# Will this change to a Trainium2 kernel pass its check?

The kernel runs 3 model parts in a row (sdxl, openelm, qwen317) on the 8 cores of one Trainium2 chip. It is written with Tile and Bass and kept as a source tree under src/, which a build step joins into one file. The check builds it, runs it in the instruction-level simulator with the race detector on, and compares the outputs with a reference. The source before the change passes.

## The change

~~~diff
--- a/src/common/exchange.py
+++ b/src/common/exchange.py
@@ -8,17 +8,21 @@
     for dst, src, kind, pattern, sizes in sends:
         inc += cc.remote_dma_broadcast_einops(dst, src, remote_sem=recv, sizes=sizes or None, **{kind: pattern})
     cc.wait_inc(recv, inc, acquire=acquire, block_collective=block)
-def mark(k, cc, sem, delay):
-    cc.remote_sem_update_broadcast(sem, signals=TO_THE_HBM_SIBLING)
-    cc.wait_inc(sem, 1, block_collective=True)
+def mark(k, delay=1, pair=None):
+    if pair:
+        cc, sem = pair
+        cc.remote_sem_update_broadcast(sem, signals=TO_THE_HBM_SIBLING)
+        cc.wait_inc(sem, 1, block_collective=True)
     with section(k, "mark") as s:
         for _ in range(delay):
             s.pool.wait(s.pool, s.pool.did(s.pool.eng.memset(k.t["mark"][:], 0.0)))
         s.finished(s.pool, "mark")
 @contextmanager
-def around(k, groups, stream=None):
-    received = [ap for _, acquire in groups for ap in acquire]
-    with k.tc.collective(replica_groups=ALL, shared_outs=received, sems=len(groups), stream=stream) as cc:
+def around(k, groups, stream=None, output=None):
+    received = [ap for _, acquire in groups for ap in acquire] + ([output[0][:]] if output else [])
+    with k.tc.collective(replica_groups=ALL, shared_outs=received, sems=len(groups) + bool(output), stream=stream) as cc:
+        if output:
+            to_rank_zero(k, cc, [(cc.sems[-1], *output)])
         left = list(zip(cc.sems, groups))
         def send_next():
             recv, (sends, acquire) = left.pop(0)
@@ -31,12 +35,12 @@
         gather(k, cc, cc.sems[1:], pairs, delay)
         if output:
             to_rank_zero(k, cc, [(cc.sems[0], *output)])
-def gather(k, cc, sems, pairs, delay=0):
+def gather(k, cc, sems, pairs, delay=0, block=True):
     counts = [cc.remote_dma_broadcast_einops(dst, src, remote_sem=recv, repeat="R p f -> S p R f") for recv, (dst, src) in zip(sems, pairs)]
     if delay:
-        mark(k, cc, sems[-1], delay)
+        mark(k, delay, (cc, sems[-1]))
     for recv, count, (dst, _) in zip(sems, counts, pairs):
-        cc.wait_inc(recv, count, acquire=[dst], block_collective=True)
+        cc.wait_inc(recv, count, acquire=[dst], block_collective=block)
 def to_rank_zero(k, cc, sends, own=True):
     for rank, arm in arms(k):
         if rank:
--- a/src/common/fold.py
+++ b/src/common/fold.py
@@ -22,8 +22,7 @@
                                      start=first and i == steps[0], stop=last and i == steps[-1])
         counts.append(pe.did(inst))
     return counts
-PIECES = ((0, 2), (2, 5))
-def layer_norm(s, pair, n, gain, bias, xg, xn, st, small, stage, eps, ahead=None, beside=None):
+def layer_norm(s, pair, n, gain, bias, xg, xn, cuts, st, small, stage, eps, ahead=None, beside=None):
     k, pe, act, dve = s.k, s.pe, s.act, s.dve
     bn, mom, tot = st[:, 0:12].rearrange("p (a b) -> p a b", b=6), st[:, 12:14], st[:, 14:18]
     ahead() if ahead else warm(s, 2, stage)
@@ -52,15 +51,15 @@
     dve.wait(dve, dve.did(dve.eng.scalar_tensor_tensor(out=halves(xg[:]), in0=pair[:, :, 0:320], scalar=tot[:, 0:1], in1=halves(gain), op0=Alu.subtract, op1=Alu.mult)))
     beat(s, dve, stage)
     dve.wait(act, a)
-    pieces = [slice(128 * a, 128 * b) for a, b in PIECES]
+    pieces = [slice(128 * a, 128 * b) for a, b in cuts]
     return [dve.did(dve.eng.scalar_tensor_tensor(out=xn[:, c], in0=xg[:, c], scalar=r, in1=bias[:, c], op0=Alu.mult, op1=Alu.add)) for c in pieces]
-def turn(s, xn, ready, outs, banks):
+def turn(s, xn, ready, cuts, outs, banks):
     pe, done = s.pe, []
-    for (a, b), bank, n, lane, out in zip(PIECES, banks, ready, (s.act, s.dve), outs):
+    for (a, b), bank, n, lane, out in zip(cuts, banks, ready, (s.act, s.dve, s.act), outs):
         ps = bank.bitcast(BF16)[:, 0:128 * (b - a)].rearrange("p (j n) -> p j n", j=b - a)
         pe.wait(*n)
         for j in range(a, b):
             inst = pe.eng.transpose(ps[:, j - a, :], xn[:, 128 * j:128 * j + 128], s.k.t["ident"][:, :])
-        done.append(lane.take(pe, pe.did(inst), out, ps.rearrange("p j (c n) -> p j c n", c=2)))
+        done.append((lane, lane.take(pe, pe.did(inst), out, ps.rearrange("p j (c n) -> p j c n", c=2))))
     return done
 
--- a/src/common/outputs.py
+++ b/src/common/outputs.py
@@ -3,9 +3,10 @@
 def own(s, dst, src):
     s.pool.did(s.pool.eng.tensor_copy(dst[:, 0, :], src[:]))
     s.finished(s.pool, dst, src)
-def store(k, rows, last):
-    for rank, _ in arms(k, mybir.EngineType.SP, mybir.EngineType.Activation):
+def store(k, rows, last=False):
+    queues = (k.sp, k.act) if last else (k.sp,)
+    for rank, _ in arms(k, mybir.EngineType.SP, *[mybir.EngineType.Activation] * last):
         if not rank:
-            for i, (out, src) in enumerate(rows + last):
-                (k.act if i > len(rows) else k.sp).dma_start(out=out, in_=src)
+            for i, (out, src) in enumerate(rows):
+                queues[i % len(queues)].dma_start(out=out, in_=src)
 
--- a/src/common/quarter.py
+++ b/src/common/quarter.py
@@ -14,7 +14,7 @@
     width, t = ps.shape[-1], s.k.t
     ss, r, xb = st[:, 0:1], st[:, 1:2], t["rows_bf"][:, 0:width]
     act.wait(pe, n)
-    warm(s, 2, stage)
+    warm(s, 1, stage)
     squares = act.did(act.eng.activation(t["squares"][:, 0:width], ps, Act.Square, accum_out=ss))
     pe.wait(act, squares)
     act.wait(pe, pe.did(pe.eng.matmul(small[:, 0:1], t["pair4"][:, :], ss, start=True, stop=True)))
@@ -24,7 +24,6 @@
     act.wait(act, act.did(act.eng.activation(r, small[:, 0:1], Act.Ln, scale=1.0 / (4 * width), bias=k.eps[eps])))
     beat(s, act, stage)
     dve.wait(act, act.did(act.eng.activation(r, r, Act.Exp, scale=-0.5)))
-    beat(s, act, stage)
     pe.wait(dve, dve.did(dve.eng.tensor_scalar(out=t["diag"][:], in0=t["ident"][:, :], scalar1=r, scalar2=None, op0=Alu.mult)))
     blocks = width // 128
     v = bank[:, 0:width].rearrange("p (j n) -> p j n", j=blocks)
--- a/src/openelm/attn.py
+++ b/src/openelm/attn.py
@@ -1,7 +1,7 @@
 from src.common.arena import BF16
 from src.common.order import section
 from src.common.softmax import divide, exponentials, minus_max
-from src.common.warm import paced, warm
+from src.common.warm import warm
 from src.openelm.config import KEY_HEADS, TOKENS
 from src.openelm.rows import norm_turn
 def attend(s):
@@ -57,19 +57,20 @@
     return pe.did(project(2))
 def sums(t):
     return t.bank("e_attn", "sums")[:, 0:384]
+def start(s):
+    t = s.k.t
+    s.pe.eng.matmul(sums(t), t["identf"][:, :], t["resid"][:, 0:384], start=True, stop=False)
 def run(k):
     t = k.t
     with section(k, "openelm_attn") as s:
         s.early(s.act, t["ste"][:, 20:21], t["e_P"][:, 0, 0:1])
         s.early(s.dve, t["ste"][:, 16:17])
-        s.pe.eng.matmul(sums(t), t["identf"][:, :], t["resid"][:, 0:384], start=True, stop=False)
         warm(s, 2, "e_attn")
-        paced(s, 2, "e_attn")
         n = attend(s)
         counts = norm_turn(s, sums(t), n, [t["e_hSa"][:], t["e_hSb"][:, 0:4, :], t["e_hSb"][:, 4:8, :]], "openelm_g_m", t.bank("e_attn", "small"), t.bank("e_attn", "rows_turned"), "e_attn")
         s.ready(s.dve, counts[0], t["e_hSa"])
         s.ready(s.dve, counts[2], t["e_hSb"])
-        s.finished(s.pe, *(t[x] for x in ("e_qT", "kvR", "ident", "identf", "pair4", "e_mask", "e_v", "e_P", "e_PT", "e_mT", "e_wo", "resid", "rows_bf", "diag", "ste")), *k.pair)
+        s.finished(s.pe, *(t[x] for x in ("e_qT", "kvR", "ident", "pair4", "e_mask", "e_v", "e_P", "e_PT", "e_mT", "e_wo", "rows_bf", "diag", "ste")), *k.pair)
         s.finished(s.act, *(t[x] for x in ("e_P", "ste", "e_PT", "e_mT", "squares", "epsc")), *k.pair)
         s.finished(s.dve, *(t[x] for x in ("e_v", "e_P", "e_PT", "e_mT", "rows_bf", "diag", "ident", "ste", "vecs1", "resid")), *k.pair)
 
--- a/src/openelm/ffn.py
+++ b/src/openelm/ffn.py
@@ -1,10 +1,11 @@
 from src.common.banks import Banks
-from src.common.exchange import all_gather, around, pieces_to_owners
+from src.common.exchange import around, pieces_to_owners
 from src.common.kernel import Act
 from src.common.matmul import gated, partial_sums
 from src.common.order import section
 from src.common.warm import paced, warm
 from src.openelm.config import KT, ROWS, SENT, TOKENS
+from src.qwen317 import rows as intake
 def up(s, banks):
     t, last, first = s.k.t, len(ROWS) - 1, SENT[0]
     pieces_ = [t[f"e_hR{c}"][:].rearrange("p r (i m t) -> p i m r t", i=n, m=2) for c, n in zip("ab", SENT)]
@@ -34,30 +35,29 @@
     t = k.t
     with section(k, "openelm_ffn") as s:
         s.act.eng.preload_act_table(Act.Silu)
-        warm(s, 6, "e_ffn")
-        paced(s, 6, "e_ffn")
+        intake.start(s)
+        warm(s, 3, "e_ffn")
+        paced(s, 5, "e_ffn")
         s.dve.did(s.dve.eng.memset(t["e_hid"][64:128, len(ROWS) - 1, :], 0.0))
         banks = Banks(s, "e_ffn")
         ready = up(s, banks)
         partial_sums(s, banks, lambda a, m: t["e_hid"][:, a, 128 * m:128 * m + 128], lambda a: t["e_wdn"][:, a, :], range(len(ROWS)), ready,
                      pieces(t), (s.act, s.dve, s.act))
-        s.finished(s.pe, "ident", "e_hRa", "e_hRb", "e_wg", "e_wu", "e_wdn", "e_hid")
+        s.finished(s.pe, "ident", "identf", "resid", "e_hRa", "e_hRb", "e_wg", "e_wu", "e_wdn", "e_hid")
         s.finished(s.act, "e_sil", *k.pair)
         s.finished(s.dve, "e_sil", "e_hid", *k.pair)
-def gather(k):
-    all_gather(k, [(k.t["e_hR" + x][:], k.t["e_hS" + x][:].rearrange("p k n -> p (k n)")) for x in "ab"])
+def rows(k):
+    return [(k.t["e_hR" + x][:], k.t["e_hS" + x][:].rearrange("p k n -> p (k n)")) for x in "ab"]
 def exchange(k):
     t = k.t
-    return around(k, pieces_to_owners([(t["e_rsRa"], [(0, t["e_rsS0"])]), (t["e_rsRb"], [(0, t["e_rsS1a"]), (768, t["e_rsS1b"])])]), stream="sums")
-class Total:
-    def __init__(self, s):
-        t = s.k.t
-        self.s, self.p = s, t.bank("q_intake", "sums")[:, 0:384]
-        s.pe.eng.matmul(self.p, t["identf"][:, :], t["resid"][:, 0:384], start=True, stop=False)
-    def take(self):
-        t, pe = self.s.k.t, self.s.pe
-        for m, name in enumerate(("e_rsRa", "e_rsRb")):
-            for q in range(4):
-                inst = pe.eng.matmul(self.p[32 * q:32 * q + 32, :], t["sumE"][:, m].rearrange("p e t -> p (e t)"), t[name][:, 384 * q:384 * q + 384], start=False, stop=m == 1)
-        return self.s.act.take(pe, pe.did(inst), t["y1"][:], self.p)
+    return around(k, pieces_to_owners([(t["e_rsRa"], [(0, t["e_rsS0"])]), (t["e_rsRb"], [(0, t["e_rsS1a"]), (768, t["e_rsS1b"])])]), stream="sums",
+                  output=(t["y0R"], t["y0"]))
+def total(s):
+    t, pe = s.k.t, s.pe
+    p = t.bank("q_intake", "sums")[:, 0:384]
+    pe.eng.matmul(p, t["identf"][:, :], t["resid"][:, 0:384], start=True, stop=False)
+    for m, name in enumerate(("e_rsRa", "e_rsRb")):
+        for q in range(4):
+            inst = pe.eng.matmul(p[32 * q:32 * q + 32, :], t["sumE"][:, m].rearrange("p e t -> p (e t)"), t[name][:, 384 * q:384 * q + 384], start=False, stop=m == 1)
+    return s.act.take(pe, pe.did(inst), t["y1"][:], p)
 
--- a/src/openelm/hand_over.py
+++ b/src/openelm/hand_over.py
@@ -1,6 +1,6 @@
 from src.common.order import section
 from src.common.outputs import own
-from src.openelm import qkv
+from src.openelm import attn, qkv
 from src.openelm.rows import Intake
 from src.sdxl import ffn
 from src.common.warm import paced, warm
@@ -23,7 +23,10 @@
         y0.take()
         kv, q = qkv.project(s, ready)
         qkv.keys(s, kv)
-        qkv.queries(s, q)
+        def next_sums():
+            s.pe.wait(s.dve)
+            attn.start(s)
+        qkv.queries(s, q, next_sums)
         s.finished(s.pe, *(t[x] for x in ("ident", "identf", "pair4", "sumE", "sumO", "lanes7", "rows7", "rsRa", "rsRb", "resid", "rows_bf", "diag", "ste", "e_hT", "e_wq", "e_wkv", "e_rot")), *k.pair)
         s.finished(s.act, *(t[x] for x in ("y0", "hid", "squares", "ste", "epsc", "e_q5", "e_sq")), *k.pair)
         s.finished(s.dve, *(t[x] for x in ("y0", "hid", "rows_bf", "diag", "ident", "ste", "vecs1", "e_hT", "resid", "e_q5", "e_qr", "e_rot", "e_sq", "e_tmp", "e_tab", "e_qT")), *k.pair)
--- a/src/openelm/plan.py
+++ b/src/openelm/plan.py
@@ -4,7 +4,7 @@
              ("kv_turned", (1,), ("small",)), ("q_turned", (2,), ("turned",))],
     "e_attn": [("scores", (0, 1, 2), ()), ("spare", (5,), ()), ("turned", (3, 4, 5), ("spare",)), ("values", (6,), ()), ("sums", (7,), ()),
                ("mixed", (6, 0, 3), ("values", "scores", "turned")), ("small", (1,), ("scores",)), ("rows_turned", (2,), ("scores",))],
-    "e_ffn": [("spare", (7,), ()), ("ring", tuple(range(8)), ("spare",))],
+    "e_ffn": [("picked", (7,), ()), ("spare", (6,), ()), ("ring", tuple(range(7)), ("spare",))],
 }
 REGIONS = [
     ("e_wq", 25600, [128, 12, 768], BF16, "s_ag", "e_in"),
@@ -20,8 +20,8 @@
     ("e_iq", 211072, [128, 1], F32, "s_ag", "s_ffn"),
     ("e_ik", 206080, [128, 256], BF16, "s_ffn", "s_ffn"),
     ("kvR", 125952, [128, 8, 3, 32], BF16, "s_oproj", "e_attn"),
-    ("e_hRa", 150528, [128, 8, 128], BF16, "e_ag", "e_ffn"),
-    ("e_hRb", 152576, [128, 8, 256], BF16, "e_ag", "e_ffn"),
+    ("e_hRa", 127488, [128, 8, 128], BF16, "s_oproj", "e_ffn"),
+    ("e_hRb", 141312, [128, 8, 256], BF16, "s_oproj", "e_ffn"),
     ("e_rsRa", 156672, [128, 1536], BF16, "e_rs", "q_in"),
     ("e_rsRb", 159744, [128, 1536], BF16, "e_rs", "q_in"),
     ("y1R", 61440, [128, 8, 384], BF16, "e_ffn", "end"),
--- a/src/openelm/qkv.py
+++ b/src/openelm/qkv.py
@@ -1,6 +1,6 @@
 from src.common.arena import BF16
 from src.common.kernel import Act, Alu, AX
-from src.common.warm import beat, warm
+from src.common.warm import warm
 from src.openelm.config import EPS
 def project(s, ready):
     t, pe = s.k.t, s.pe
@@ -50,16 +50,17 @@
     m = pe.did(pe.eng.transpose(ps[:, 0:96], t["e_rot"][:, 4:6, :].rearrange("p a n -> p (a n)"), t["ident"][0:96, 0:96]))
     act.wait(pe, m)
     s.ready(act, act.did(act.eng.copy(t["e_kvS"][:], ps[:, 0:96])), t["e_kvS"])
-def queries(s, n):
+def queries(s, n, meanwhile):
     t, pe, act, dve, heads = s.k.t, s.pe, s.act, s.dve, Turn(s, slice(0, 4))
     p = t.pair_of("e_in", "products")[0:96, 0, 0:256]
     a = act.take(pe, n, t["e_q5"][:, 0:4, :], p)
     squares = act.did(act.eng.activation(heads.sq, p, Act.Square))
-    beat(s, act, "e_in", 2)
     dve.wait(act, a)
     turned = heads.products()
     dve.wait(act, squares)
     act.wait(dve, dve.did(dve.eng.tensor_reduce(out=heads.ss, in_=heads.sq, axis=AX.X, op=Alu.add)))
+    meanwhile()
+    warm(s, 2, "e_in")
     pe.wait(dve, heads.scale(turned, heads.rstd()))
     pq = t.bank("e_in", "q_turned")[0:64].bitcast(BF16)[:, 0:384].rearrange("p (g n) -> p g n", g=4)
     for g in range(4):
@@ -67,7 +68,6 @@
     dve.wait(pe, pe.did(inst))
     for j in range(3):
         dve.did(dve.eng.tensor_copy(t["e_qT"][:, j, :].rearrange("p (g e) -> p g e", g=4), pq[:, :, 32 * j:32 * j + 32]))
-    warm(s, 1, "e_in")
 def sends(k):
     t = k.t
     return [(t["kvR"][:].rearrange("p r j e -> p r (j e)"), t["e_kvS"][:], "repeat", "R p f -> S p R f", {})], [t["kvR"][:]]
--- a/src/qwen317/ffn.py
+++ b/src/qwen317/ffn.py
@@ -6,8 +6,6 @@
 from src.common.order import section
 from src.common.outputs import store
 from src.common.warm import paced, warm
-from src.openelm import hand_over
-from src.qwen317 import intake
 from src.qwen317.config import HALF, HIDDEN, KT
 def gains(s):
     t = s.k.t
@@ -83,8 +81,6 @@
     t = k.t
     with k.tc.collective(replica_groups=ALL, shared_outs=[t["q_rsR"][:], t["y2R"][:, 1:8, :]], sems=2) as cc:
         issue(cc, cc.sems[0], [to_owners(t["q_rsR"][:, 512 * n:512 * n + 512], t[f"q_rsS{n}"]) for n in range(4)], [t["q_rsR"][:]])
-        hand_over.own_out(k)
-        intake.own_out(k)
         total(k)
         to_rank_zero(k, cc, [(cc.sems[1], t["y2R"], t["y2R"][:, 0, :])], own=False)
 def total(k):
@@ -110,5 +106,5 @@
         s.finished(pe, k.pair[2], t["pickQ"], t["resid"], t["ident"], t["sumQ"], t["q_rsR"])
 def store_out(k):
     out = k.outs[2].rearrange("(r t) (q f) -> (t q) r f", r=8, q=4)
-    store(k, hand_over.rows_out(k) + intake.rows_out(k), [(out[32 * i:32 * i + 32], k.t["y2R"][32 * i:32 * i + 32]) for i in range(2)])
+    store(k, [(out[32 * i:32 * i + 32], k.t["y2R"][32 * i:32 * i + 32]) for i in range(2)], last=True)
 
--- a/src/qwen317/intake.py
+++ b/src/qwen317/intake.py
@@ -1,11 +1,10 @@
 from src.common.order import section
-from src.common.outputs import own
-from src.common.quarter import Picked, rms_turn
-from src.common.warm import paced, warm
-from src.openelm import ffn
+from src.common.outputs import own, store
+from src.common.quarter import rms_turn
+from src.common.warm import warm
+from src.openelm import ffn, hand_over
+from src.qwen317 import rows
 from src.qwen317.config import EPS
-PIECES = [(0, 0, 0, 0, 384), (0, 384, 1, 0, 128), (1, 0, 1, 128, 256), (1, 256, 2, 0, 256),
-          (2, 0, 2, 256, 128), (2, 128, 3, 0, 384), (3, 0, 0, 0, 384), (3, 384, 1, 0, 128)]
 def run(k):
     t = k.t
     with section(k, "openelm_to_qwen") as s:
@@ -14,28 +13,24 @@
         s.early(s.act, t["squares"][:, 0:1], t["ste"][:, 0:1])
         s.early(dve, t["rows_bf"][:, 0:1], t["diag"][:, 0:1])
         s.seal(s.act)
-        ps, y1 = t.bank("q_intake", "picked"), ffn.Total(s)
-        picked = Picked(s, ps, PIECES)
-        picked.add(lambda q: t["identf"][:, 32 * q:32 * q + 32], lambda q, f: t["resid"][:, f], first=True)
         warm(s, 2, "q_intake")
-        paced(s, 3, "q_intake")
-        n = picked.add(lambda q: t["sumE"][:, 0].rearrange("p e t -> p (e t)"), lambda q, f: t["e_rsRa"][:, 384 * q + f.start:384 * q + f.stop], last=True)
+        ps, n = rows.finish(s)
         v, m = rms_turn(s, ps, n, t["ste"], t.bank("q_intake", "small"), t.bank("q_intake", "turned"), EPS, "q_intake")
         out = t["q_hS"][:].rearrange("p (j q) n -> p j q n", j=4)
         dve.wait(pe, m)
         for j in range(4):
             n = dve.did(dve.eng.tensor_copy(out[:, j], v[:, j, 0:96].rearrange("p (q n) -> p q n", q=3)[:, :, 0:16]))
         s.ready(dve, n, t["q_hS"])
-        s.ready(s.act, y1.take(), t["y1"])
+        s.ready(s.act, ffn.total(s), t["y1"])
         dve.did(dve.eng.tensor_copy(t["resid"][:, 0:512], ps))
-        s.finished(pe, *(t[x] for x in ("e_rsRa", "e_rsRb", "identf", "ident", "sumE", "pair4", "resid", "rows_bf", "diag", "ste")), *k.pair[0:3])
-        s.finished(s.act, *(t[x] for x in ("squares", "ste", "epsc")), *k.pair[0:3])
-        s.finished(dve, *(t[x] for x in ("rows_bf", "diag", "ident", "ste", "resid")), *k.pair[0:3])
-def own_out(k):
+        s.finished(pe, *(t[x] for x in ("e_rsRa", "e_rsRb", "identf", "ident", "sumE", "pair4", "resid", "rows_bf", "diag", "ste")), *k.pair)
+        s.finished(s.act, *(t[x] for x in ("squares", "ste", "epsc")), *k.pair)
+        s.finished(dve, *(t[x] for x in ("rows_bf", "diag", "ident", "ste", "resid")), *k.pair)
+def store_out(k):
+    t = k.t
+    hand_over.own_out(k)
     with section(k, "own_y1") as s:
-        own(s, k.t["y1R"], k.t["y1"])
-def rows_out(k):
-    t = k.t
+        own(s, t["y1R"], t["y1"])
     out = k.outs[1].rearrange("(h r v) (q f) -> q h v r f", h=2, r=8, q=4)
-    return [(out[q, h], t["y1R"][32 * q + 16 * h:32 * q + 16 * h + 16]) for q in range(4) for h in range(2)]
+    store(k, hand_over.rows_out(k) + [(out[q, h], t["y1R"][32 * q + 16 * h:32 * q + 16 * h + 16]) for q in range(4) for h in range(2)])
 
--- a/src/qwen317/plan.py
+++ b/src/qwen317/plan.py
@@ -1,13 +1,13 @@
 from src.common.arena import F32, BF16
 BANKS = {
-    "q_intake": [("sums", (0,), ()), ("picked", (2,), ()), ("small", (3,), ()), ("turned", (4,), ()), ("spare", (5,), ())],
+    "q_intake": [("sums", (0,), ()), ("small", (3,), ()), ("turned", (4,), ()), ("spare", (5,), ())],
     "q_ffn": [("gated", (0, 1, 2, 3), ()), ("turned", (4, 5), ()), ("spare", (7,), ()), ("down", (6, 7, 0, 1), ("gated", "spare"))],
     "q_sum": [("sums", (2, 3), ()), ("spare", (4,), ())],
 }
 REGIONS = [
     *((f"q_wg{i}", 12288 * i, [128, 8, 768], BF16, "s_rs", "q_ffn") for i in range(2)),
     *((f"q_wu{i}", 24576 + 12288 * i, [128, 8, 768], BF16, "e_ag", "q_ffn") for i in range(2)),
-    *((f"q_wdn{a}", 105472 + 12288 * a, [128, 3, 2048], BF16, "e_ag", "q_ffn") for a in range(2)),
+    *((f"q_wdn{a}", 105472 + 12288 * a, [128, 3, 2048], BF16, "e_rs", "q_ffn") for a in range(2)),
     ("pickQ", 211136, [128, 64], F32, "s_ffn", "q_sum"),
     ("q_hR", 147456, [128, 8, 192], BF16, "q_ag", "q_ffn"),
     ("q_rsR", 156672, [128, 2048], BF16, "q_rs", "q_sum"),
--- /dev/null
+++ b/src/qwen317/rows.py
@@ -0,0 +1,12 @@
+from src.common.quarter import Picked
+PIECES = [(0, 0, 0, 0, 384), (0, 384, 1, 0, 128), (1, 0, 1, 128, 256), (1, 256, 2, 0, 256),
+          (2, 0, 2, 256, 128), (2, 128, 3, 0, 384), (3, 0, 0, 0, 384), (3, 384, 1, 0, 128)]
+def picked(s):
+    return Picked(s, s.k.t.bank("e_ffn", "picked"), PIECES)
+def start(s):
+    t = s.k.t
+    picked(s).add(lambda q: t["identf"][:, 32 * q:32 * q + 32], lambda q, f: t["resid"][:, f], first=True)
+def finish(s):
+    t, p = s.k.t, picked(s)
+    return p.ps, p.add(lambda q: t["sumE"][:, 0].rearrange("p e t -> p (e t)"), lambda q, f: t["e_rsRa"][:, 384 * q + f.start:384 * q + f.stop], last=True)
+
--- a/src/schedule.py
+++ b/src/schedule.py
@@ -37,7 +37,7 @@
         with cross.exchange(k) as exchange:
             rows.first(k)
             exchange.rows()
-            stream.go("gate1", "up0", got=["h2Ra", "h2Rb"])
+            stream.go("gate1", "up0", got=["h2Ra", "h2Rb"], behind=True)
             cross.run(k)
             exchange.sums()
             stream.go("up1", sent=["coS0", "coS1"], got=["coR0", "coR1"])
@@ -47,20 +47,20 @@
             stream.go("down0", "down1", "e_qkv", "e_wo0", "e_wo1", "e_gate", sent=["h3Sa"])
             ffn.run(k)
             exchange.hidden_sums()
-            stream.go("e_wo2", "e_up", *q("gate", 0, 1), sent=["rsS0", "rsS1", "rsS2", "rsS3a", "rsS3b"])
+            stream.go("e_wo2", "e_up", sent=["rsS0", "rsS1", "rsS2", "rsS3a", "rsS3b"])
             hand_over.run(k)
             exchange.keys()
-            exchange.output()
-        stream.go("e_down", *q("gate", 1, 3), sent=["e_kvS"])
-        e_attn.run(k)
-        e_ffn.gather(k)
-        stream.go(*q("gate", 3, 8), *q("up", 0, 3), sent=["e_hSa", "e_hSb"])
+            stream.go("e_down", *q("gate", 0, 2), sent=["e_kvS"])
+            e_attn.run(k)
+            exchange.next_gather()
         with e_ffn.exchange(k):
+            stream.go(*q("gate", 2, 8), *q("up", 0, 2), sent=["e_hSa", "e_hSb"])
             e_ffn.run(k)
-        stream.go(*q("up", 3, 7), sent=["e_rsS0", "e_rsS1a", "e_rsS1b"])
+        stream.go(*q("up", 2, 6), sent=["e_rsS0", "e_rsS1a", "e_rsS1b"])
         q_intake.run(k)
         q_ffn.gather(k)
-        stream.go(*q("up", 7, 8), *q("down", 0, 4), behind=True)
+        stream.go(*q("up", 6, 8), *q("down", 0, 4), behind=True)
+        q_intake.store_out(k)
         q_ffn.run(k)
         q_ffn.exchange(k)
         q_ffn.store_out(k)
--- a/src/sdxl/config.py
+++ b/src/sdxl/config.py
@@ -7,5 +7,6 @@
 BLOCKS = 5
 CKV = 160
 HIDDEN = 5
-ROWS_SENT = (0, 1, 5, 6), (2, 3, 4, 7, 8, 9)
+PAIR_CUTS, GATHER_CUTS = ((0, 3), (3, 5)), ((0, 1), (1, 3), (3, 5))
+PAIR_TILES, GATHER_TILES = ([[5 * c + j for c in range(2) for j in range(a, b)] for a, b in cuts] for cuts in (PAIR_CUTS, GATHER_CUTS))
 
--- a/src/sdxl/cross.py
+++ b/src/sdxl/cross.py
@@ -1,15 +1,15 @@
 from contextlib import contextmanager
 from src.common.arena import BF16
-from src.common.exchange import beside, gather, issue, to_rank_zero, to_sibling
-from src.common.fold import PIECES, project
+from src.common.exchange import beside, gather, issue, mark, to_sibling
+from src.common.fold import project
 from src.common.order import section
 from src.common.softmax import divide, exponentials, minus_max
 from src.common.warm import warm
-from src.openelm import qkv as e_qkv
+from src.openelm import ffn as e_ffn, qkv as e_qkv
 from src.sdxl import ffn
-from src.sdxl.config import BLOCKS, ROWS_SENT, SCALE
+from src.sdxl.config import BLOCKS, PAIR_CUTS, PAIR_TILES, SCALE
 GROUPS = ((0, 0, 3), (0, 3, 2), (1, 0, 3), (1, 3, 2))
-TILES = [kk for piece in ROWS_SENT for kk in piece]
+TILES = [kk for piece in PAIR_TILES for kk in piece]
 def turn_keys(s):
     t, pe, act = s.k.t, s.pe, s.act
     view = t.bank("rows", "keys_turned").bitcast(BF16).rearrange("p (k n) -> p k n", k=8)[:, 0:BLOCKS, :]
@@ -30,7 +30,7 @@
     def queries(self, g, lane):
         s, t, (side, first, n) = self.s, self.s.k.t, GROUPS[g]
         ps = t.bank("cross", "queries", g).rearrange("p (b n) -> p b n", b=8)
-        piece = lambda kk: next((x, kk % 5 - a) for x, (a, b) in zip("ab", PIECES) if a <= kk % 5 < b)
+        piece = lambda kk: next((x, kk % 5 - a) for x, (a, b) in zip("ab", PAIR_CUTS) if a <= kk % 5 < b)
         rows = lambda kk: t[("h2S", "h2R")[side] + piece(kk)[0]][:, kk // 5, piece(kk)[1], :]
         for b in range(n):
             for kk in TILES:
@@ -132,20 +132,21 @@
         self.k, self.cc = k, cc
     def rows(self):
         to_sibling(self.k, self.cc, self.cc.sems[0:1], [(self.k.t["h2R" + x], self.k.t["h2S" + x]) for x in "ab"])
+        mark(self.k)
     def sums(self):
         to_sibling(self.k, self.cc, self.cc.sems[1:2], [(self.k.t[f"coR{b}"], self.k.t[f"coS{b}"]) for b in range(2)])
     def gather(self):
-        gather(self.k, self.cc, self.cc.sems[2:4], ffn.rows(self.k))
+        gather(self.k, self.cc, self.cc.sems[2:5], ffn.rows(self.k))
     def hidden_sums(self):
-        for recv, (sends, acquire) in zip(self.cc.sems[4:6], ffn.sums(self.k)):
+        for recv, (sends, acquire) in zip(self.cc.sems[5:7], ffn.sums(self.k)):
             issue(self.cc, recv, sends, acquire)
     def keys(self):
-        issue(self.cc, self.cc.sems[6], *e_qkv.sends(self.k))
-    def output(self):
-        to_rank_zero(self.k, self.cc, [(self.cc.sems[7], self.k.t["y0R"], self.k.t["y0"])])
+        issue(self.cc, self.cc.sems[7], *e_qkv.sends(self.k))
+    def next_gather(self):
+        gather(self.k, self.cc, self.cc.sems[8:10], e_ffn.rows(self.k), block=False)
 @contextmanager
 def exchange(k):
-    names = "h2Ra", "h2Rb", "coR0", "coR1", "h3Ra", "h3Rb", "rsRa", "rsRb", "kvR", "y0R"
-    with beside(k, [k.t[n][:] for n in names], 8) as cc:
+    names = "h2Ra", "h2Rb", "coR0", "coR1", "h3Ra", "h3Rb", "h3Rc", "rsRa", "rsRb", "kvR", "e_hRa", "e_hRb"
+    with beside(k, [k.t[n][:] for n in names], 10) as cc:
         yield Exchange(k, cc)
 
--- a/src/sdxl/ffn.py
+++ b/src/sdxl/ffn.py
@@ -8,12 +8,12 @@
 from src.common.setup import ROWS7
 from src.common.warm import paced, warm
 from src.openelm import tables
-from src.sdxl.config import HIDDEN, ROWS_SENT
+from src.sdxl.config import GATHER_TILES, HIDDEN
 def pieces(t):
     return [(m, 0, t[f"rsS{m}"]) for m in range(3)] + [(3, 0, t["rsS3a"]), (3, 640, t["rsS3b"])]
 def up(s, banks):
     t, rows = s.k.t, {}
-    for name, tiles_ in zip(("h3Ra", "h3Rb"), ROWS_SENT):
+    for name, tiles_ in zip(("h3Ra", "h3Rb", "h3Rc"), GATHER_TILES):
         view = t[name][:].rearrange("p r (k m t) -> p k m r t", k=len(tiles_), m=4)
         rows |= {kk: view[:, i] for i, kk in enumerate(tiles_)}
     gates, ups, done, order = {}, {}, {-2: 0, -1: 0}, list(rows)
@@ -26,7 +26,7 @@
         if n:
             out[i] = q, ps, n
     ahead = 8 - HIDDEN
-    for steps in ROWS_SENT[:-1]:
+    for steps in GATHER_TILES[:-1]:
         for i in range(HIDDEN):
             product(gates, t["s_wg"], i, steps)
             if i < ahead:
@@ -35,9 +35,9 @@
         done[i] = gated(s, banks, gates[i], ups[i], t["gel"][:, i % 2, :], done[i - 2], t["hid"][:, i, :], Act.Gelu_apprx_tanh,
                         vec(s.k, "sdxl_b_gate", i), vec(s.k, "sdxl_b_up", i))
     for i in range(HIDDEN):
-        product(gates, t["s_wg"], i, ROWS_SENT[-1])
+        product(gates, t["s_wg"], i, GATHER_TILES[-1])
         if i < ahead:
-            product(ups, t["s_wu"], i, ROWS_SENT[-1])
+            product(ups, t["s_wu"], i, GATHER_TILES[-1])
             hidden(i)
     for i in range(ahead, HIDDEN):
         product(ups, t["s_wu"], i)
@@ -58,11 +58,11 @@
         ready = up(s, banks)
         partial_sums(s, banks, lambda i, m: t["hid"][:, i, 128 * m:128 * m + 128], lambda i: t["s_wdn"][:, i, :], range(HIDDEN), ready,
                      pieces(t), (s.dve, s.act, s.act))
-        s.finished(s.pe, "ident", "vstage1", "h3Ra", "h3Rb", "s_wg", "s_wu", "s_wdn", "hid")
+        s.finished(s.pe, "ident", "vstage1", "h3Ra", "h3Rb", "h3Rc", "s_wg", "s_wu", "s_wdn", "hid")
         s.finished(s.act, "gel", "vecs1", *k.pair)
         s.finished(s.dve, "gel", "hid", "vecs1", *k.pair)
 def rows(k):
-    return [(k.t["h3R" + x][:], k.t["h3S" + x][:].rearrange("p c j n -> p (c j n)")) for x in "ab"]
+    return [(k.t["h3R" + x][:], k.t["h3S" + x][:].rearrange("p c j n -> p (c j n)")) for x in "abc"]
 def sums(k):
     t = k.t
     return pieces_to_owners([(t["rsRa"], [(1280 * m, t[f"rsS{m}"]) for m in range(3)]), (t["rsRb"], [(0, t["rsS3a"]), (640, t["rsS3b"])])])
--- a/src/sdxl/loads.py
+++ b/src/sdxl/loads.py
@@ -15,8 +15,8 @@
         out["w" + n] = [(dst, dst[:, a:b, :], w[:, a:b, :]) for a, b in zip(cuts, cuts[1:])]
     for n in ("gate", "up"):
         dst, w = t["s_w" + n[0]], tiles(ins["sdxl_w_" + n])
-        for i in range(2):
-            out[f"{n}{i}"] = [(dst, dst[:, 5 * i:5 * i + 5, :], w[:, 5 * i:5 * i + 5, :])]
+        for i, (a, b) in enumerate(((0, 7), (7, 10))):
+            out[f"{n}{i}"] = [(dst, dst[:, a:b, :], w[:, a:b, :])]
     for i, load in enumerate(in_columns(t["s_wdn"], t["s_wdn"][:], tiles(ins["sdxl_w_down"]))):
         out[f"down{i}"] = [load]
     return out
--- a/src/sdxl/plan.py
+++ b/src/sdxl/plan.py
@@ -5,7 +5,7 @@
     "attn": [("scores", (0, 1), ()), ("turned", (2, 3), ()), ("mixed", (4, 4, 4), ()), ("spare", (7,), ()), ("product", (6,), ()),
              ("out0", (5, 7, 6), ("product", "spare")), ("out1", (0, 1, 3, 2), ("scores", "turned")), ("idle", (4,), ("mixed",))],
     "rows": [("sums", (0, 1), ()), ("spread", (2, 3, 4, 5), ()), ("small", (2,), ("spread",)),
-             ("turned", (3, 2), ("spread", "small")), ("keys_turned", (7,), ()), ("next", (4, 5), ("spread",)), ("spare", (6,), ())],
+             ("keys_turned", (7,), ()), ("turned", (3, 2, 7), ("spread", "small", "keys_turned")), ("next", (4, 5), ("spread",)), ("spare", (6,), ())],
     "cross": [("next", (4, 5), ()), ("queries", (6, 7, 6, 7), ()), ("scores", (0, 1, 2, 3), ()), ("spare", (7,), ("queries",)),
               ("turned", (0, 1, 2, 3), ("scores",)), ("mixed", (6, 7, 6, 7), ("queries", "spare")), ("theirs", (2, 3), ("turned",))],
     "ffn": [("spare", (7,), ()), ("vectors", (6,), ()), ("ring", tuple(range(8)), ("spare", "vectors"))],
@@ -29,9 +29,8 @@
     ("norm4", 25600, [128, 4, 640], BF16, "s_rows", "s_rows"),
     ("xg", 105472, [128, 640], F32, "s_rows", "s_rows"),
     *((f"opR{m}", 37120 + 2560 * m, [128, 1280], BF16, "s_self", "s_oproj") for m in range(2)),
-    ("ckvR", 141312, [128, 8, 320], BF16, "s_self", "s_rows"),
-    ("h3Ra", 146432, [128, 8, 256], BF16, "s_oproj", "s_ffn"),
-    ("h3Rb", 150528, [128, 8, 384], BF16, "s_oproj", "s_ffn"),
+    ("ckvR", 141312, [128, 8, 320], BF16, "s_self", "s_mix"),
+    *((f"h3R{c}", a, [128, 8, 128 * n], BF16, "s_oproj", "s_ffn") for c, a, n in (("a", 146432, 1), ("b", 148480, 2), ("c", 152576, 2))),
     ("rsRa", 156672, [128, 3840], BF16, "s_oproj", "e_in"),
     ("rsRb", 164352, [128, 1280], BF16, "s_oproj", "e_in"),
     ("y0R", 166912, [128, 8, 640], BF16, "s_oproj", "end"),
@@ -54,8 +53,8 @@
     ("ckT", 92160 + 1280, [128, 5, 128], BF16, "s_rows", "s_rows"),
     ("c_xn", 94720, [128, 640], BF16, "s_rows", "s_rows"),
     *((f"{n}H", 90880 + 1280 * i, [128, 640], BF16, "s_oproj", "s_rows") for i, n in enumerate(("ck", "cv"))),
-    *((f"h2{x}a", 85760 + 1280 * i, [128, 2, 2, 64], BF16, "s_rows", "s_rows") for i, x in enumerate("SR")),
-    *((f"h2{x}b", 86272 + 1280 * i, [128, 2, 3, 64], BF16, "s_rows", "s_rows") for i, x in enumerate("SR")),
+    *((f"h2{x}a", 85760 + 1280 * i, [128, 2, 3, 64], BF16, "s_rows", "s_rows") for i, x in enumerate("SR")),
+    *((f"h2{x}b", 86528 + 1280 * i, [128, 2, 2, 64], BF16, "s_rows", "s_rows") for i, x in enumerate("SR")),
     *((f"co{x}{b}", 88320 + 640 * (2 * i + b), [128, 320], BF16, "s_rows", "s_rows") for i, x in enumerate("SR") for b in range(2)),
     ("cqT", 96000, [128, 10, 64], BF16, "s_rows", "s_rows"),
     ("cmT", 97280, [128, 10, 64], BF16, "s_rows", "s_rows"),
@@ -63,8 +62,7 @@
     ("cPT", 101120, [128, 10, 128], BF16, "s_rows", "s_rows"),
     ("stc", 103680, [128, 32], F32, "s_rows", "s_rows"),
     ("f_xn", 103808, [128, 640], BF16, "s_rows", "s_rows"),
-    ("h3Sa", 139776, [128, 2, 2, 64], BF16, "s_rows", "s_ag"),
-    ("h3Sb", 140288, [128, 2, 3, 64], BF16, "s_rows", "s_ag"),
+    *((f"h3S{c}", a, [128, 2, n, 64], BF16, "s_rows", "s_ag") for c, a, n in (("a", 139776, 1), ("b", 140032, 2), ("c", 140544, 2))),
     ("hid", 187392, [128, 5, 512], BF16, "s_ffn", "s_ffn"),
     ("gel", 192512, [128, 2, 512], BF16, "s_ffn", "s_ffn"),
     *((f"rsS{m}", 194560 + 2560 * m, [128, 1280], BF16, "s_ffn", "s_rs") for m in range(3)),
--- a/src/sdxl/rows.py
+++ b/src/sdxl/rows.py
@@ -2,12 +2,12 @@
 from src.common.order import section
 from src.common.warm import warm
 from src.sdxl import cross
-from src.sdxl.config import EPS
-def norm(s, sums, n, i, xn, pieces, **shadow):
+from src.sdxl.config import EPS, GATHER_CUTS, PAIR_CUTS
+def norm(s, sums, n, i, xn, cuts, pieces, **shadow):
     t = s.k.t
-    n = layer_norm(s, sums, n, t["norm4"][:, 2 * i, :], t["norm4"][:, 2 * i + 1, :], t["xg"], xn, t["stl"], t.bank("rows", "small"), "rows", EPS, **shadow)
-    n = turn(s, xn, [(s.dve, m) for m in n], [x[:].rearrange("p c j n -> p j c n") for x in pieces], t.banks("rows", "turned"))
-    for lane, m, x in zip((s.act, s.dve), n, pieces):
+    n = layer_norm(s, sums, n, t["norm4"][:, 2 * i, :], t["norm4"][:, 2 * i + 1, :], t["xg"], xn, cuts, t["stl"], t.bank("rows", "small"), "rows", EPS, **shadow)
+    n = turn(s, xn, [(s.dve, m) for m in n], cuts, [x[:].rearrange("p c j n -> p j c n") for x in pieces], t.banks("rows", "turned"))
+    for (lane, m), x in zip(n, pieces):
         s.ready(lane, m, x)
 def spread(s):
     t, put = s.k.t, []
@@ -40,7 +40,7 @@
         start_from(s, again, t["xr"], t["turnX"], 0)
         add_row(s, again, 1)
         n = add_partial(s, sums)
-        norm(s, sums, n, 0, t["c_xn"], (t["h2Sa"], t["h2Sb"]), ahead=lambda: add_partial(s, again, last=False),
+        norm(s, sums, n, 0, t["c_xn"], PAIR_CUTS, (t["h2Sa"], t["h2Sb"]), ahead=lambda: add_partial(s, again, last=False),
              beside=lambda: cross.turn_keys(s))
         s.finished(s.pe, "opR0", "opR1", "sumF", "xr", "turnX", "rows7", "lanes7", "ident", "pair2", "ckH", "c_xn", "stl", *k.pair)
         s.seal(s.act, s.dve)
@@ -54,10 +54,10 @@
         s.early(s.act, t["cmT"][:, 1, 0:1])
         for b in range(2):
             counts.append(s.pe.did(s.pe.eng.matmul(sums[:, b, 0:320], t["ident"][:, :], t[f"coR{b}"][:], start=False, stop=True)))
-        norm(s, sums, counts, 1, t["f_xn"], (t["h3Sa"], t["h3Sb"]))
+        norm(s, sums, counts, 1, t["f_xn"], GATHER_CUTS, (t["h3Sa"], t["h3Sb"], t["h3Sc"]))
         s.dve.did(s.dve.eng.tensor_copy(halves(t["resid"][:]), sums[:, :, 0:320]))
         s.finished(s.pe, "coR0", "coR1", "ident", "pair2", "f_xn", "stl", *k.pair[1:])
         s.seal(s.act)
-        s.finished(s.act, "stl", "epsc", "cmT", k.pair[1])
+        s.finished(s.act, "stl", "epsc", "cmT", k.pair[1], k.pair[3])
         s.finished(s.dve, "resid", "norm4", "xg", "stl", "f_xn", "cmT", *k.pair[1:3])
 
~~~

## Review

The change rests on the ordering in src/common/order.py. What do section, finished, ready, early and seal order?

~~~text
$ cat -n src/common/order.py | sed -n '1,63p'
1	from contextlib import contextmanager
2	from concourse import mybir
3	class Lane:
4	    def __init__(self, name, eng, sem):
5	        self.name, self.eng, self.sem = name, eng, sem
6	        self.start()
7	    def start(self):
8	        self.n, self.seen = 0, {}
9	    def did(self, inst):
10	        inst.then_inc(self.sem, 1)
11	        self.n += 1
12	        return self.n
13	    def wait(self, lane, n=None):
14	        n = lane.n if n is None else n
15	        if self.seen.get(lane.name, 0) < n:
16	            self.eng.wait_ge(lane.sem, n)
17	            self.seen[lane.name] = n
18	    def copy(self, out, src, scale=None):
19	        if self.name == "act":
20	            return self.did(self.eng.copy(out, src) if scale is None else self.eng.activation(out, src, mybir.ActivationFunctionType.Copy, scale=scale))
21	        if scale is None:
22	            return self.did(self.eng.tensor_copy(out, src))
23	        return self.did(self.eng.tensor_scalar(out=out, in0=src, scalar1=scale, scalar2=None, op0=mybir.AluOpType.mult))
24	    def take(self, pe, n, out, src, scale=None):
25	        self.wait(pe, n)
26	        return self.copy(out, src, scale)
27	class Section:
28	    def __init__(self, k, done):
29	        self.k, self.done, self.last, self.sealed = k, done, [], []
30	        self.pe, self.act, self.dve, self.pool = (k.lanes[n] for n in ("pe", "act", "dve", "pool"))
31	        for lane in k.lanes.values():
32	            lane.start()
33	    def ready(self, lane, n, *tensors):
34	        self.done.setdefault((lane.sem, n), []).extend(t[:] for t in tensors)
35	    def finished(self, lane, *tensors):
36	        self.last.append((lane, [self.k.t[t] if isinstance(t, str) else t for t in tensors]))
37	    def early(self, lane, *parts):
38	        for part in parts:
39	            if lane.name == "act":
40	                lane.did(lane.eng.copy(part, self.k.t["epsc"][0:part.shape[0], 0:1]))
41	            else:
42	                lane.did(lane.eng.memset(part, 0.0))
43	        lane.wait(lane)
44	    def touch(self, bank, *tensors):
45	        for t in tensors:
46	            col = self.k.t[t][:, 0, 0:1]
47	            self.pe.eng.matmul(bank[0:1, 0:1], col, col, start=True, stop=True)
48	    def seal(self, *lanes):
49	        self.sealed += lanes
50	    def close(self):
51	        for lane in self.sealed:
52	            mark = self.k.t["seal_" + lane.name]
53	            lane.did(lane.eng.copy(mark[:], self.k.t["epsc"][0:1, 0:1]) if lane.name == "act" else lane.eng.memset(mark[:], 0.0))
54	            self.finished(lane, mark)
55	        for lane, tensors in self.last:
56	            self.ready(lane, lane.n, *tensors)
57	@contextmanager
58	def section(k, name):
59	    done = {}
60	    with k.tc.tile_critical(name=name, done=done):
61	        s = Section(k, done)
62	        yield s
63	        s.close()
~~~

Hazards to decide: bank 7 held from e_attn start and from e_ffn to intake. Which OpenELM banks meet?

~~~text
$ cat -n src/openelm/plan.py | sed -n '1,51p'
1	from src.common.arena import F32, BF16
2	BANKS = {
3	    "e_in": [("picked", (0,), ()), ("small", (1,), ()), ("turned", (2,), ()), ("spare", (3,), ()), ("products", (4, 5), ()), ("sums", (6, 7), ()),
4	             ("kv_turned", (1,), ("small",)), ("q_turned", (2,), ("turned",))],
5	    "e_attn": [("scores", (0, 1, 2), ()), ("spare", (5,), ()), ("turned", (3, 4, 5), ("spare",)), ("values", (6,), ()), ("sums", (7,), ()),
6	               ("mixed", (6, 0, 3), ("values", "scores", "turned")), ("small", (1,), ("scores",)), ("rows_turned", (2,), ("scores",))],
7	    "e_ffn": [("spare", (7,), ()), ("ring", tuple(range(8)), ("spare",))],
8	}
9	REGIONS = [
10	    ("e_wq", 25600, [128, 12, 768], BF16, "s_ag", "e_in"),
11	    ("e_wkv", 44032, [128, 2, 12, 192], BF16, "s_ag", "e_in"),
12	    ("e_wo", 53248, [128, 6, 1536], BF16, "s_ag", "e_attn"),
13	    ("e_wg", 71680, [128, 12, 448], BF16, "s_ag", "e_ffn"),
14	    ("e_wu", 82432, [128, 12, 448], BF16, "s_rs", "e_ffn"),
15	    ("e_wdn", 93184, [128, 4, 1536], BF16, "s_ag", "e_ffn"),
16	    ("e_tab", 207360, [96, 4, 5, 32], F32, "s_ffn", "e_in"),
17	    ("e_mask", 209920, [128, 256], BF16, "s_ffn", "e_attn"),
18	    ("e_cs", 210688, [96, 2, 32], BF16, "s_ag", "s_ffn"),
19	    ("e_g", 210816, [96, 2, 64], BF16, "s_ag", "s_ffn"),
20	    ("e_iq", 211072, [128, 1], F32, "s_ag", "s_ffn"),
21	    ("e_ik", 206080, [128, 256], BF16, "s_ffn", "s_ffn"),
22	    ("kvR", 125952, [128, 8, 3, 32], BF16, "s_oproj", "e_attn"),
23	    ("e_hRa", 150528, [128, 8, 128], BF16, "e_ag", "e_ffn"),
24	    ("e_hRb", 152576, [128, 8, 256], BF16, "e_ag", "e_ffn"),
25	    ("e_rsRa", 156672, [128, 1536], BF16, "e_rs", "q_in"),
26	    ("e_rsRb", 159744, [128, 1536], BF16, "e_rs", "q_in"),
27	    ("y1R", 61440, [128, 8, 384], BF16, "e_ffn", "end"),
28	    ("ste", 132352, [128, 32], F32, "e_in", "q_in"),
29	    ("rows_bf", 177152, [128, 512], BF16, "e_in", "q_in"),
30	    ("squares", 193536, [128, 512], BF16, "e_in", "q_in"),
31	    ("diag", 211392, [128, 128], BF16, "e_in", "q_in"),
32	    ("e_hT", 178176, [128, 12, 32], BF16, "e_in", "e_in"),
33	    ("e_q5", 179200, [96, 5, 64], F32, "e_in", "e_in"),
34	    ("e_qr", 186880, [96, 5, 64], F32, "e_in", "e_in"),
35	    ("e_tmp", 180480, [96, 4, 5, 32], F32, "e_in", "e_in"),
36	    ("e_rot", 183040, [96, 6, 64], BF16, "e_in", "e_in"),
37	    ("e_kvS", 183808, [128, 96], BF16, "e_in", "e_kv"),
38	    ("e_qT", 184064, [64, 3, 128], BF16, "e_in", "e_attn"),
39	    ("e_v", 184832, [128, 3, 2, 64], BF16, "e_attn", "e_attn"),
40	    ("e_P", 185600, [128, 3, 256], BF16, "e_attn", "e_attn"),
41	    ("e_sq", 185600, [96, 5, 64], F32, "e_in", "e_in"),
42	    ("e_PT", 187392, [128, 3, 2, 128], BF16, "e_attn", "e_attn"),
43	    ("e_mT", 188928, [128, 6, 32], BF16, "e_attn", "e_attn"),
44	    ("e_hSa", 189440, [128, 4, 32], BF16, "e_attn", "e_ag"),
45	    ("e_hSb", 189696, [128, 8, 32], BF16, "e_attn", "e_ag"),
46	    ("e_hid", 190208, [128, 4, 256], BF16, "e_ffn", "e_ffn"),
47	    ("e_sil", 192512, [128, 2, 256], BF16, "e_ffn", "e_ffn"),
48	    ("e_rsS0", 194560, [128, 1536], BF16, "e_ffn", "e_rs"),
49	    *((f"e_rsS1{c}", 197632 + 1536 * i, [128, 768], BF16, "e_ffn", "e_rs") for i, c in enumerate("ab")),
50	    ("y1", 200704, [128, 384], BF16, "q_in", "end"),
51	]
~~~

The plan shows e_in sums on banks 6 and 7, and e_attn sums on bank 7. In hand_over, who reads those banks before the added next_sums matmul overwrites bank 7?

~~~text
$ cat -n src/openelm/hand_over.py | sed -n '1,36p'
1	from src.common.order import section
2	from src.common.outputs import own
3	from src.openelm import qkv
4	from src.openelm.rows import Intake
5	from src.sdxl import ffn
6	from src.common.warm import paced, warm
7	def run(k):
8	    t = k.t
9	    with section(k, "sdxl_to_openelm") as s:
10	        s.act.eng.preload_act_table_set("natural_log_exp_and_others")
11	        s.early(s.act, t["hid"][:, 0, 0:1], t["squares"][:, 0:1], t["ste"][:, 0:1], t["e_q5"][:, 0, 0:1])
12	        s.early(s.dve, t["hid"][:, 1, 0:1], t["rows_bf"][:, 0:1], t["diag"][:, 0:1], t["e_hT"][:, 0, 0:1], t["e_q5"][:, 4, 0:1], t["e_qr"][:, 4, 0:1], t["e_tmp"][:, 0, 0, 0:1], t["e_rot"][:, 0, 0:1])
13	        s.act.wait(s.dve)
14	        s.seal(s.act)
15	        y0, rows = ffn.Total(s), Intake(s)
16	        paced(s, 2, "e_in")
17	        for m in range(3):
18	            rows.add(m, "rsRa", 1280 * m)
19	        y0.first()
20	        n = rows.add(3, "rsRb", 0, last=True)
21	        y0.last()
22	        ready = rows.norm(n)
23	        y0.take()
24	        kv, q = qkv.project(s, ready)
25	        qkv.keys(s, kv)
26	        qkv.queries(s, q)
27	        s.finished(s.pe, *(t[x] for x in ("ident", "identf", "pair4", "sumE", "sumO", "lanes7", "rows7", "rsRa", "rsRb", "resid", "rows_bf", "diag", "ste", "e_hT", "e_wq", "e_wkv", "e_rot")), *k.pair)
28	        s.finished(s.act, *(t[x] for x in ("y0", "hid", "squares", "ste", "epsc", "e_q5", "e_sq")), *k.pair)
29	        s.finished(s.dve, *(t[x] for x in ("y0", "hid", "rows_bf", "diag", "ident", "ste", "vecs1", "e_hT", "resid", "e_q5", "e_qr", "e_rot", "e_sq", "e_tmp", "e_tab", "e_qT")), *k.pair)
30	def own_out(k):
31	    with section(k, "own_y0") as s:
32	        own(s, k.t["y0R"], k.t["y0"])
33	def rows_out(k):
34	    t = k.t
35	    out = k.outs[0].rearrange("(h r u) (c f) -> c h u r f", h=2, r=8, c=2)
36	    return [(out[c, h], t["y0R"][64 * c + 32 * h:64 * c + 32 * h + 32]) for c in range(2) for h in range(2)]
~~~

In src/openelm/rows.py, where is resid written, and by which lane?

~~~text
$ cat -n src/openelm/rows.py | sed -n '1,30p'
1	from src.common.consts import vec
2	from src.common.kernel import Alu
3	from src.common.quarter import Picked, rms_turn
4	from src.common.setup import ROWS7
5	from src.openelm.config import EPS, KT, OWN
6	PIECES = [(0, 0, 0, 0, 384), (1, 0, 0, 384, 256), (1, 256, 1, 0, 128), (2, 0, 1, 128, 384), (3, 0, 1, 512, 128), (3, 128, 0, 0, 256)]
7	def norm_turn(s, ps, n, outs, gain, small, bank, stage=None):
8	    t, dve, third = s.k.t, s.dve, KT // 3
9	    v, m = rms_turn(s, ps, n, t["ste"], small, bank, EPS, stage)
10	    dve.wait(s.pe, m)
11	    counts = []
12	    for j, out in enumerate(outs):
13	        g = vec(s.k, gain, third * j, third).unsqueeze(2).broadcast_to([128, third, OWN])
14	        counts.append(dve.did(dve.eng.tensor_tensor(out=out, in0=v[:, j, :].rearrange("p (q n) -> p q n", q=4), in1=g, op=Alu.mult)))
15	    dve.did(dve.eng.tensor_copy(t["resid"][:, 0:384], ps))
16	    return counts
17	class Intake:
18	    def __init__(self, s):
19	        self.s, t = s, s.k.t
20	        self.ps = t.bank("e_in", "picked")
21	        self.picked = Picked(s, self.ps, PIECES)
22	        b = ROWS7.index("b_down")
23	        self.picked.add(lambda c: t["identf"][:, 64 * c + 1:64 * c + 64:2], lambda c, f: t["resid"][:, f], first=True)
24	        self.picked.add(lambda c: t["lanes7"][:, b, 64 * c:64 * c + 32], lambda c, f: t["rows7"][:, f])
25	    def add(self, m, name, at, last=False):
26	        t = self.s.k.t
27	        return self.picked.add(lambda c: t["sumO"][:, m, :], lambda c, f: t[name][:, at + 640 * c + f.start:at + 640 * c + f.stop], last=last)
28	    def norm(self, n):
29	        t = self.s.k.t
30	        return norm_turn(self.s, self.ps[:, 0:384], n, [t["e_hT"][:, a:a + 4, :] for a in (0, 4, 8)], "openelm_g_a", t.bank("e_in", "small"), t.bank("e_in", "turned"), "e_in")
~~~

norm_turn writes resid on DVE at rows.py line 15 before project; next_sums waits for the DVE counter at that point. Which lane copies SDXL sums bank 7 in y0.take, and does PE also order after it?

~~~text
$ cat -n src/sdxl/ffn.py | sed -n '14,90p'
14	def up(s, banks):
15	    t, rows = s.k.t, {}
16	    for name, tiles_ in zip(("h3Ra", "h3Rb"), ROWS_SENT):
17	        view = t[name][:].rearrange("p r (k m t) -> p k m r t", k=len(tiles_), m=4)
18	        rows |= {kk: view[:, i] for i, kk in enumerate(tiles_)}
19	    gates, ups, done, order = {}, {}, {-2: 0, -1: 0}, list(rows)
20	    def product(out, w, i, steps=order):
21	        if steps[0] == order[0]:
22	            out[i] = banks.take()
23	        q, ps = out[i]
24	        n = accumulate(s, ps, lambda kk: w[:, kk, 128 * i:128 * i + 128], lambda kk: rows[kk], steps,
25	                       first=steps[0] == order[0], last=steps[-1] == order[-1])
26	        if n:
27	            out[i] = q, ps, n
28	    ahead = 8 - HIDDEN
29	    for steps in ROWS_SENT[:-1]:
30	        for i in range(HIDDEN):
31	            product(gates, t["s_wg"], i, steps)
32	            if i < ahead:
33	                product(ups, t["s_wu"], i, steps)
34	    def hidden(i):
35	        done[i] = gated(s, banks, gates[i], ups[i], t["gel"][:, i % 2, :], done[i - 2], t["hid"][:, i, :], Act.Gelu_apprx_tanh,
36	                        vec(s.k, "sdxl_b_gate", i), vec(s.k, "sdxl_b_up", i))
37	    for i in range(HIDDEN):
38	        product(gates, t["s_wg"], i, ROWS_SENT[-1])
39	        if i < ahead:
40	            product(ups, t["s_wu"], i, ROWS_SENT[-1])
41	            hidden(i)
42	    for i in range(ahead, HIDDEN):
43	        product(ups, t["s_wu"], i)
44	        hidden(i)
45	    return {i: (s.dve, done[i]) for i in range(HIDDEN)}
46	def run(k):
47	    t = k.t
48	    with section(k, "sdxl_ffn") as s:
49	        s.act.eng.preload_act_table(Act.Gelu_apprx_tanh)
50	        warm(s, 4, "ffn")
51	        copied = turn_vectors(s, 1, t.bank("ffn", "vectors"))()
52	        paced(s, 7, "ffn")
53	        for lane in (s.pe, s.act, s.dve):
54	            lane.wait(s.dve, copied)
55	        make_orders(s)
56	        tables.make(s)
57	        banks = Banks(s, "ffn")
58	        ready = up(s, banks)
59	        partial_sums(s, banks, lambda i, m: t["hid"][:, i, 128 * m:128 * m + 128], lambda i: t["s_wdn"][:, i, :], range(HIDDEN), ready,
60	                     pieces(t), (s.dve, s.act, s.act))
61	        s.finished(s.pe, "ident", "vstage1", "h3Ra", "h3Rb", "s_wg", "s_wu", "s_wdn", "hid")
62	        s.finished(s.act, "gel", "vecs1", *k.pair)
63	        s.finished(s.dve, "gel", "hid", "vecs1", *k.pair)
64	def rows(k):
65	    return [(k.t["h3R" + x][:], k.t["h3S" + x][:].rearrange("p c j n -> p (c j n)")) for x in "ab"]
66	def sums(k):
67	    t = k.t
68	    return pieces_to_owners([(t["rsRa"], [(1280 * m, t[f"rsS{m}"]) for m in range(3)]), (t["rsRb"], [(0, t["rsS3a"]), (640, t["rsS3b"])])])
69	class Total:
70	    def __init__(self, s):
71	        t = s.k.t
72	        self.s, self.p = s, t.pair_of("e_in", "sums")
73	        start_from(s, self.p, t["resid"], t["identf"], ROWS7.index("b_down"))
74	    def add(self, m, b, name, at):
75	        t = self.s.k.t
76	        for c in range(2):
77	            lanes = slice(64 * c + 32 * (m // 2), 64 * c + 32 * (m // 2) + 32)
78	            col = at + 640 * c + 320 * b
79	            inst = self.s.pe.eng.matmul(self.p[lanes, b, 0:320], t["sumE"][:, m % 2].rearrange("p e t -> p (e t)"), t[name][:, col:col + 320], start=False, stop=m % 2 == 1)
80	        return inst
81	    def first(self):
82	        for b in range(2):
83	            for m in (0, 2, 1):
84	                self.add(m, b, "rsRa", 1280 * m)
85	    def last(self):
86	        self.counts = [self.s.pe.did(self.add(3, b, "rsRb", 0)) for b in range(2)]
87	    def take(self):
88	        for b, lane in enumerate((self.s.act, self.s.dve)):
89	            cols = slice(320 * b, 320 * b + 320)
90	            lane.take(self.s.pe, self.counts[b], self.s.k.t["y0"][:, cols], self.p[:, b, 0:320])
~~~

DVE copies SDXL sums bank 1 of the pair in take. In src/openelm/qkv.py, which PE, ACT and DVE steps stand before the meanwhile call in queries?

~~~text
$ cat -n src/openelm/qkv.py | sed -n '1,73p'
1	from src.common.arena import BF16
2	from src.common.kernel import Act, Alu, AX
3	from src.common.warm import beat, warm
4	from src.openelm.config import EPS
5	def project(s, ready):
6	    t, pe = s.k.t, s.pe
7	    p, counts = t.pair_of("e_in", "products"), []
8	    for b, width in ((1, 128), (0, 256)):
9	        for i in range(12):
10	            pe.wait(s.dve, ready[i // 4])
11	            tile = 3 * (i % 4) + i // 4
12	            for h in range(3):
13	                w = t["e_wkv"][:, :, tile, 64 * h:64 * h + 64] if b else t["e_wq"][:, tile, 256 * h:256 * h + 256]
14	                inst = pe.eng.matmul(p[32 * h:32 * h + 32, b, 0:width], t["e_hT"][:, i, :], w, start=i == 0, stop=i == 11)
15	        counts.append(pe.did(inst))
16	    return counts
17	class Turn:
18	    def __init__(self, s, heads):
19	        self.s, self.heads, t = s, heads, s.k.t
20	        self.q, self.turned, self.rot, self.sq = (t[n][:, heads, :] for n in ("e_q5", "e_qr", "e_rot", "e_sq"))
21	        self.ss, self.r = (t["ste"][0:96, a + heads.start:a + heads.stop] for a in (4, 10))
22	    def rstd(self):
23	        act, k = self.s.act, self.s.k
24	        act.wait(act, act.did(act.eng.activation(self.r, self.ss, Act.Ln, scale=1.0 / 64, bias=k.eps[EPS][0:96, :])))
25	        return act.did(act.eng.activation(self.r, self.r, Act.Exp, scale=-0.5))
26	    def products(self):
27	        t, dve = self.s.k.t, self.s.dve
28	        tmp, tab = t["e_tmp"][:, :, self.heads, :], t["e_tab"][:, :, self.heads, :]
29	        for kind, half in enumerate((0, 1, 1, 0)):
30	            n = dve.did(dve.eng.tensor_tensor(out=tmp[:, kind], in0=self.q[:, :, 32 * half:32 * half + 32], in1=tab[:, kind], op=Alu.mult))
31	        dve.wait(dve, n)
32	        dve.did(dve.eng.tensor_tensor(out=self.turned[:, :, 0:32], in0=tmp[:, 0], in1=tmp[:, 1], op=Alu.subtract))
33	        return dve.did(dve.eng.tensor_tensor(out=self.turned[:, :, 32:64], in0=tmp[:, 2], in1=tmp[:, 3], op=Alu.add))
34	    def scale(self, turned, rstd):
35	        dve, n = self.s.dve, self.heads.stop - self.heads.start
36	        dve.wait(dve, turned)
37	        dve.wait(self.s.act, rstd)
38	        return dve.did(dve.eng.tensor_tensor(out=self.rot, in0=self.turned, in1=self.r.unsqueeze(2).broadcast_to([96, n, 64]), op=Alu.mult))
39	def keys(s, n):
40	    t, pe, act, dve, key = s.k.t, s.pe, s.act, s.dve, Turn(s, slice(4, 5))
41	    p = t.pair_of("e_in", "products")
42	    d = dve.take(pe, n, t["e_q5"][:, 4, :], p[0:96, 1, 0:64])
43	    dve.copy(t["e_rot"][:, 5, :], p[0:96, 1, 64:128])
44	    act.wait(dve, d)
45	    act.wait(act, act.did(act.eng.activation(t["e_sq"][:, 4, :], t["e_q5"][:, 4, :], Act.Square, accum_out=key.ss)))
46	    rstd = key.rstd()
47	    dve.wait(dve, d)
48	    pe.wait(dve, key.scale(key.products(), rstd))
49	    ps = t.bank("e_in", "kv_turned").bitcast(BF16)
50	    m = pe.did(pe.eng.transpose(ps[:, 0:96], t["e_rot"][:, 4:6, :].rearrange("p a n -> p (a n)"), t["ident"][0:96, 0:96]))
51	    act.wait(pe, m)
52	    s.ready(act, act.did(act.eng.copy(t["e_kvS"][:], ps[:, 0:96])), t["e_kvS"])
53	def queries(s, n):
54	    t, pe, act, dve, heads = s.k.t, s.pe, s.act, s.dve, Turn(s, slice(0, 4))
55	    p = t.pair_of("e_in", "products")[0:96, 0, 0:256]
56	    a = act.take(pe, n, t["e_q5"][:, 0:4, :], p)
57	    squares = act.did(act.eng.activation(heads.sq, p, Act.Square))
58	    beat(s, act, "e_in", 2)
59	    dve.wait(act, a)
60	    turned = heads.products()
61	    dve.wait(act, squares)
62	    act.wait(dve, dve.did(dve.eng.tensor_reduce(out=heads.ss, in_=heads.sq, axis=AX.X, op=Alu.add)))
63	    pe.wait(dve, heads.scale(turned, heads.rstd()))
64	    pq = t.bank("e_in", "q_turned")[0:64].bitcast(BF16)[:, 0:384].rearrange("p (g n) -> p g n", g=4)
65	    for g in range(4):
66	        inst = pe.eng.transpose(pq[:, g, :], t["e_rot"][:, g, :], t["ident"][0:96, 0:96])
67	    dve.wait(pe, pe.did(inst))
68	    for j in range(3):
69	        dve.did(dve.eng.tensor_copy(t["e_qT"][:, j, :].rearrange("p (g e) -> p g e", g=4), pq[:, :, 32 * j:32 * j + 32]))
70	    warm(s, 1, "e_in")
71	def sends(k):
72	    t = k.t
73	    return [(t["kvR"][:].rearrange("p r j e -> p r (j e)"), t["e_kvS"][:], "repeat", "R p f -> S p R f", {})], [t["kvR"][:]]
~~~

The DVE count in next_sums covers the copy in take, so the bank 7 overwrite in e_in is ordered. In src/common/quarter.py, how does Picked decide start and stop flags when start and finish build two separate objects?

~~~text
$ cat -n src/common/quarter.py | sed -n '1,33p'
1	from src.common.kernel import Act, Alu
2	from src.common.warm import beat, warm
3	class Picked:
4	    def __init__(self, s, ps, pieces):
5	        self.s, self.ps, self.pieces = s, ps, pieces
6	    def add(self, lhs, rhs, first=False, last=False):
7	        quarters = [piece[0] for piece in self.pieces]
8	        for i, (q, a, rows, f, n) in enumerate(self.pieces):
9	            start, stop = first and q not in quarters[:i], last and q not in quarters[i + 1:]
10	            inst = self.s.pe.eng.matmul(self.ps[32 * q:32 * q + 32, a:a + n], lhs(rows), rhs(rows, slice(f, f + n)), start=start, stop=stop)
11	        return self.s.pe.did(inst) if last else None
12	def rms_turn(s, ps, n, st, small, bank, eps, stage):
13	    k, pe, act, dve = s.k, s.pe, s.act, s.dve
14	    width, t = ps.shape[-1], s.k.t
15	    ss, r, xb = st[:, 0:1], st[:, 1:2], t["rows_bf"][:, 0:width]
16	    act.wait(pe, n)
17	    warm(s, 2, stage)
18	    squares = act.did(act.eng.activation(t["squares"][:, 0:width], ps, Act.Square, accum_out=ss))
19	    pe.wait(act, squares)
20	    act.wait(pe, pe.did(pe.eng.matmul(small[:, 0:1], t["pair4"][:, :], ss, start=True, stop=True)))
21	    dve.wait(act, squares)
22	    dve.did(dve.eng.tensor_copy(xb, ps))
23	    warm(s, 1, stage)
24	    act.wait(act, act.did(act.eng.activation(r, small[:, 0:1], Act.Ln, scale=1.0 / (4 * width), bias=k.eps[eps])))
25	    beat(s, act, stage)
26	    dve.wait(act, act.did(act.eng.activation(r, r, Act.Exp, scale=-0.5)))
27	    beat(s, act, stage)
28	    pe.wait(dve, dve.did(dve.eng.tensor_scalar(out=t["diag"][:], in0=t["ident"][:, :], scalar1=r, scalar2=None, op0=Alu.mult)))
29	    blocks = width // 128
30	    v = bank[:, 0:width].rearrange("p (j n) -> p j n", j=blocks)
31	    for j in range(blocks):
32	        inst = pe.eng.matmul(v[:, j, :], xb[:, j:width:blocks], t["diag"][:], start=True, stop=True)
33	    return v, pe.did(inst)
~~~

Picked keeps no state, so bank 7 can be finished later. In intake, ffn.total now reads resid on PE after m, while DVE has waited only for m before it writes resid: a live hazard. Could the ring of seven banks fail earlier, in e_ffn.up?

~~~text
$ cat -n src/openelm/ffn.py | sed -n '8,62p'
8	def up(s, banks):
9	    t, last, first = s.k.t, len(ROWS) - 1, SENT[0]
10	    pieces_ = [t[f"e_hR{c}"][:].rearrange("p r (i m t) -> p i m r t", i=n, m=2) for c, n in zip("ab", SENT)]
11	    h = [piece[:, i] for piece, n in zip(pieces_, SENT) for i in range(n)]
12	    inside = [[(0, w, 128 * a)] for a in range(last) for w in ("e_wg", "e_wu")] + [[(0, "e_wg", 384), (64, "e_wu", 384)]]
13	    taken = [banks.take() for _ in inside]
14	    def product(b, steps):
15	        n = 128 // len(inside[b])
16	        for i in steps:
17	            for p, w, col in inside[b]:
18	                inst = s.pe.eng.matmul(taken[b][1][p:p + n, 0:TOKENS], t[w][:, 3 * (i % 4) + i // 4, col:col + n], h[i],
19	                                       start=i == 0, stop=i == KT - 1)
20	        return s.pe.did(inst) if steps[-1] == KT - 1 else None
21	    for b in range(len(inside)):
22	        product(b, range(first))
23	    done, rest = {-2: 0, -1: 0}, range(first, KT)
24	    for a in range(last):
25	        gate, up_ = ((taken[b][0], taken[b][1][:, 0:TOKENS], product(b, rest)) for b in (2 * a, 2 * a + 1))
26	        done[a] = gated(s, banks, gate, up_, t["e_sil"][:, a % 2, :], done[a - 2], t["e_hid"][:, a, :], Act.Silu)
27	    (q, ps), n = taken[-1], product(len(inside) - 1, rest)
28	    done[last] = gated(s, banks, (q, ps[0:64, 0:TOKENS], n), (q, ps[64:128, 0:TOKENS], n), t["e_sil"][64:128, last % 2, :], done[last - 2],
29	                       t["e_hid"][0:64, last, :], Act.Silu)
30	    return {a: (s.dve, done[a]) for a in range(last + 1)}
31	def pieces(t):
32	    return [(0, 0, t["e_rsS0"]), (1, 0, t["e_rsS1a"]), (1, 768, t["e_rsS1b"])]
33	def run(k):
34	    t = k.t
35	    with section(k, "openelm_ffn") as s:
36	        s.act.eng.preload_act_table(Act.Silu)
37	        warm(s, 6, "e_ffn")
38	        paced(s, 6, "e_ffn")
39	        s.dve.did(s.dve.eng.memset(t["e_hid"][64:128, len(ROWS) - 1, :], 0.0))
40	        banks = Banks(s, "e_ffn")
41	        ready = up(s, banks)
42	        partial_sums(s, banks, lambda a, m: t["e_hid"][:, a, 128 * m:128 * m + 128], lambda a: t["e_wdn"][:, a, :], range(len(ROWS)), ready,
43	                     pieces(t), (s.act, s.dve, s.act))
44	        s.finished(s.pe, "ident", "e_hRa", "e_hRb", "e_wg", "e_wu", "e_wdn", "e_hid")
45	        s.finished(s.act, "e_sil", *k.pair)
46	        s.finished(s.dve, "e_sil", "e_hid", *k.pair)
47	def gather(k):
48	    all_gather(k, [(k.t["e_hR" + x][:], k.t["e_hS" + x][:].rearrange("p k n -> p (k n)")) for x in "ab"])
49	def exchange(k):
50	    t = k.t
51	    return around(k, pieces_to_owners([(t["e_rsRa"], [(0, t["e_rsS0"])]), (t["e_rsRb"], [(0, t["e_rsS1a"]), (768, t["e_rsS1b"])])]), stream="sums")
52	class Total:
53	    def __init__(self, s):
54	        t = s.k.t
55	        self.s, self.p = s, t.bank("q_intake", "sums")[:, 0:384]
56	        s.pe.eng.matmul(self.p, t["identf"][:, :], t["resid"][:, 0:384], start=True, stop=False)
57	    def take(self):
58	        t, pe = self.s.k.t, self.s.pe
59	        for m, name in enumerate(("e_rsRa", "e_rsRb")):
60	            for q in range(4):
61	                inst = pe.eng.matmul(self.p[32 * q:32 * q + 32, :], t["sumE"][:, m].rearrange("p e t -> p (e t)"), t[name][:, 384 * q:384 * q + 384], start=False, stop=m == 1)
62	        return self.s.act.take(pe, pe.did(inst), t["y1"][:], self.p)
~~~

In src/common/banks.py, what does take do when every bank of the ring is held?

~~~text
$ cat -n src/common/banks.py | sed -n '1,13p'
1	class Banks:
2	    def __init__(self, s, stage):
3	        order = s.k.t.uses[stage]["ring"]
4	        self.s, self.order, self.i, self.free = s, list(order), 0, {}
5	    def take(self):
6	        q = self.order[self.i % len(self.order)]
7	        self.i += 1
8	        if q in self.free:
9	            self.s.pe.wait(*self.free[q])
10	        return q, self.s.k.pair[q // 2][:, q % 2, :]
11	    def read(self, q, lane, n):
12	        self.free[q] = (lane, n)
13	        return lane, n
~~~

In src/common/matmul.py, when do gated and partial_sums hand back a bank of the ring?

~~~text
$ cat -n src/common/matmul.py | sed -n '1,34p'
1	from src.common.kernel import Alu
2	def accumulate(s, ps, lhs, rhs, steps, first=True, last=True, ready=None):
3	    steps = list(steps)
4	    for i in steps:
5	        if ready:
6	            s.pe.wait(*ready[i])
7	        inst = s.pe.eng.matmul(ps, lhs(i), rhs(i), start=first and i == steps[0], stop=last and i == steps[-1])
8	    return s.pe.did(inst) if last else None
9	def gated(s, banks, gate, up, tmp, free, out, func, gate_bias=None, up_bias=None):
10	    act, dve, (gq, gp, g), (uq, up_, u) = s.act, s.dve, gate, up
11	    act.wait(s.pe, g)
12	    act.wait(dve, free)
13	    a = act.did(act.eng.activation(tmp, gp, func, **({} if gate_bias is None else dict(bias=gate_bias))))
14	    dve.wait(s.pe, u)
15	    dve.wait(act, a)
16	    if up_bias is None:
17	        n = dve.did(dve.eng.tensor_tensor(out=out, in0=up_, in1=tmp, op=Alu.mult))
18	    else:
19	        n = dve.did(dve.eng.scalar_tensor_tensor(out=out, in0=up_, scalar=up_bias, in1=tmp, op0=Alu.add, op1=Alu.mult))
20	    if banks:
21	        banks.read(gq, act, a)
22	        banks.read(uq, dve, n)
23	    return n
24	def partial_sums(s, banks, lhs, w, steps, ready, pieces, lanes):
25	    for m, c0, out in pieces:
26	        used = {}
27	        for n, a in enumerate(range(0, out.shape[-1], 512)):
28	            width = min(512, out.shape[-1] - a)
29	            q, ps = banks.take()
30	            c = accumulate(s, ps[:, 0:width], lambda i: lhs(i, m), lambda i: w(i)[:, c0 + a:c0 + a + width], steps, ready=ready)
31	            lane = lanes[n % len(lanes)]
32	            used[lane.name] = banks.read(q, lane, lane.take(s.pe, c, out[:, a:a + width], ps[:, 0:width]))
33	        for lane, c in used.values():
34	            s.ready(lane, c, out)
~~~

In src/qwen317/intake.py before the change, does the resid read by PE come before the matmul counted by m?

~~~text
$ cat -n src/qwen317/intake.py | sed -n '8,40p'
8	          (2, 0, 2, 256, 128), (2, 128, 3, 0, 384), (3, 0, 0, 0, 384), (3, 384, 1, 0, 128)]
9	def run(k):
10	    t = k.t
11	    with section(k, "openelm_to_qwen") as s:
12	        pe, dve = s.pe, s.dve
13	        s.act.eng.preload_act_table_set("natural_log_exp_and_others")
14	        s.early(s.act, t["squares"][:, 0:1], t["ste"][:, 0:1])
15	        s.early(dve, t["rows_bf"][:, 0:1], t["diag"][:, 0:1])
16	        s.seal(s.act)
17	        ps, y1 = t.bank("q_intake", "picked"), ffn.Total(s)
18	        picked = Picked(s, ps, PIECES)
19	        picked.add(lambda q: t["identf"][:, 32 * q:32 * q + 32], lambda q, f: t["resid"][:, f], first=True)
20	        warm(s, 2, "q_intake")
21	        paced(s, 3, "q_intake")
22	        n = picked.add(lambda q: t["sumE"][:, 0].rearrange("p e t -> p (e t)"), lambda q, f: t["e_rsRa"][:, 384 * q + f.start:384 * q + f.stop], last=True)
23	        v, m = rms_turn(s, ps, n, t["ste"], t.bank("q_intake", "small"), t.bank("q_intake", "turned"), EPS, "q_intake")
24	        out = t["q_hS"][:].rearrange("p (j q) n -> p j q n", j=4)
25	        dve.wait(pe, m)
26	        for j in range(4):
27	            n = dve.did(dve.eng.tensor_copy(out[:, j], v[:, j, 0:96].rearrange("p (q n) -> p q n", q=3)[:, :, 0:16]))
28	        s.ready(dve, n, t["q_hS"])
29	        s.ready(s.act, y1.take(), t["y1"])
30	        dve.did(dve.eng.tensor_copy(t["resid"][:, 0:512], ps))
31	        s.finished(pe, *(t[x] for x in ("e_rsRa", "e_rsRb", "identf", "ident", "sumE", "pair4", "resid", "rows_bf", "diag", "ste")), *k.pair[0:3])
32	        s.finished(s.act, *(t[x] for x in ("squares", "ste", "epsc")), *k.pair[0:3])
33	        s.finished(dve, *(t[x] for x in ("rows_bf", "diag", "ident", "ste", "resid")), *k.pair[0:3])
34	def own_out(k):
35	    with section(k, "own_y1") as s:
36	        own(s, k.t["y1R"], k.t["y1"])
37	def rows_out(k):
38	    t = k.t
39	    out = k.outs[1].rearrange("(h r v) (q f) -> q h v r f", h=2, r=8, q=4)
40	    return [(out[q, h], t["y1R"][32 * q + 16 * h:32 * q + 16 * h + 16]) for q in range(4) for h in range(2)]
~~~

The old intake reads resid on PE at line 17, ahead of m; the new order puts that read after m. The seven entries of taken fit the ring of seven. Does the check report the PE read and DVE write of resid as unordered?

## Verdict

1. The change starts picked in bank 7 during openelm_ffn and turns ffn.Total into ffn.total, called after rms_turn.
2. Before, Total.__init__ (openelm/ffn.py 56) read resid[:, 0:384] on PE at intake.py 17. PE then reached m, and DVE waited for m (line 25) before writing resid[:, 0:512] (line 30).
3. Now PE issues the identf-resid matmul after m. DVE still waits only for m, does four q_hS copies, then writes resid. total makes ACT wait for PE; DVE gets no such wait. PE read and DVE write of columns 0 to 383 are unordered. This should fire and weighs most.
4. Bank 7 in sdxl_to_openelm: next_sums waits for DVE, which covers the y0 copy (sdxl/ffn.py 88 to 90) and the resid write (openelm/rows.py 15). Closed.
5. The ring of seven: up takes seven banks, and partial_sums waits through Banks.free. Picked keeps no state. Closed.

Forecast: data race.

## The check

~~~text
tile_stack_sdxl_openelm_qwen317.py: 42 modules, 1954 lines
E   concourse.bass_interp.WorkerRaceCondition: Worker process crashed during simulation: 2 (exit code 1), 3 (exit code 1), 4 (exit code 1), 6 (exit code 1), 7 (exit code 1), 8 (exit code 1)
E   Worker 2 raised bass_rust.RaceCondition: Single-core race (core 1)
E   WRITE(timed_kernel/resid_131) without proper synchronization with prior op READ(timed_kernel/resid_131) which is PE instruction #1151, but this WRITE is only synchronized with PE instructions through #1150.
E   Prior Instruction I-6697 :  PE Matmult out=[dt.float32@pair0_set:[[1024, 128], [1, 384]]] in=[dt.float32@timed_kernel/resid_131_set:[[640, 128], [1, 384]], dt.float32@timed_kernel/identf_114_set:[[128, 128], [1, 128]]] start_tensor_calc=True stop_tensor_calc=False tile_size=(128, 128) tile_position=(0, 0)  layer=timed_kernel
E   Current Instruction I-6708 : DVE TensorCopy wait:S[DMAHOSTGEN0_88]>=128 out=[dt.float32@timed_kernel/resid_131_set:[[640, 128], [1, 512]]] in=[dt.float32@pair3_set+512:[[1024, 128], [1, 512]]]  update:S[lane_dve]++1 layer=timed_kernel
E   Prior READ AP: PhysicalAccessPattern(ap=[[640, 128], [1, 384]], offset=0, dtype=dt.float32, dynamic_ap_info=None, memref='timed_kernel/resid_131', memsetref='timed_kernel/resid_131_set', shape_register=None, bass_ap=None)
E   Current WRITE AP: PhysicalAccessPattern(ap=[[640, 128], [1, 512]], offset=0, dtype=dt.float32, dynamic_ap_info=None, memref='timed_kernel/resid_131', memsetref='timed_kernel/resid_131_set', shape_register=None, bass_ap=None)
E   Shadow view of prior READ:1386
E   Shadow view of current WRITE:2035
E   Prior Instruction Traceback:
E     File "test_sim_stack_sdxl_openelm_qwen317.py", line 1161, in test_tile_stack_sdxl_openelm_qwen317
E       _rtest()
E     File "test_sim_stack_sdxl_openelm_qwen317.py", line 867, in test_tile_stack_sdxl_openelm_qwen317
E       _ret = tile_stack_sdxl_openelm_qwen317_kernel(tc, ins, outs)
E     File "src/main.py:14, in tile_stack_sdxl_openelm_qwen317_kernel
E       schedule__run(common_kernel__Kernel(tc, ins, outs, schedule__STEPS))
E     File "src/schedule.py:60, in schedule__run
E       qwen317_intake__run(k)
E     File "src/qwen317/intake.py:24, in qwen317_intake__run
E       s.ready(s.act, openelm_ffn__total(s), t["y1"])
E     File "src/openelm/ffn.py:58, in openelm_ffn__total
E       pe.eng.matmul(p, t["identf"][:, :], t["resid"][:, 0:384], start=True, stop=False)
E   Current Instruction Traceback:
E     File "test_sim_stack_sdxl_openelm_qwen317.py", line 1161, in test_tile_stack_sdxl_openelm_qwen317
E       _rtest()
E     File "test_sim_stack_sdxl_openelm_qwen317.py", line 867, in test_tile_stack_sdxl_openelm_qwen317
E       _ret = tile_stack_sdxl_openelm_qwen317_kernel(tc, ins, outs)
E     File "src/main.py:14, in tile_stack_sdxl_openelm_qwen317_kernel
E       schedule__run(common_kernel__Kernel(tc, ins, outs, schedule__STEPS))
E     File "src/schedule.py:60, in schedule__run
E       qwen317_intake__run(k)
E     File "src/qwen317/intake.py:25, in qwen317_intake__run
E       dve.did(dve.eng.tensor_copy(t["resid"][:, 0:512], ps))
E   caused by RuntimeError: in instruction I-6708: OpDebugInfo(OpDebugInfoData { op_name: None, tensorizer_id: None, filename: Some("tile_stack_sdxl_openelm_qwen317.py"), lineno: Some(1238), bass_funcname: Some("qwen317_intake__run"), kernel_name: Some("test_tile_stack_sdxl_openelm_qwen317:timed_kernel"), 
E   (The other workers' errors are in this exception's `raised`, and on stderr.)
1 failed
~~~

## Finding the cause

The check reported the read and write of resid as unordered, with DVE synchronized through PE instruction 1150 and the read at 1151. The patch adds the missing wait on PE ahead of the DVE copy. Does the kernel pass once that order is present?

The message names a DVE TensorCopy that writes resid, synchronized with PE through instruction 1150, against the PE matmul 1151 that reads resid[:, 0:384] with identf into bank 0. These are src/qwen317/intake.py line 25 and src/openelm/ffn.py line 58. Before the change ffn.Total issued that matmul when it was built, ahead of rms_turn, so the DVE wait for m also covered it. The change replaced Total with total, called after rms_turn at intake.py line 24. m is counted before the matmul, and the result of total makes ACT wait, not DVE. DVE therefore may overwrite columns 0 to 383 of resid while PE still reads them. A DVE wait for the current PE count, taken after total has added its own, restores the order.

~~~diff
--- a/src/qwen317/intake.py
+++ b/src/qwen317/intake.py
@@ -22,6 +22,7 @@
             n = dve.did(dve.eng.tensor_copy(out[:, j], v[:, j, 0:96].rearrange("p (q n) -> p q n", q=3)[:, :, 0:16]))
         s.ready(dve, n, t["q_hS"])
         s.ready(s.act, ffn.total(s), t["y1"])
+        dve.wait(pe)
         dve.did(dve.eng.tensor_copy(t["resid"][:, 0:512], ps))
         s.finished(pe, *(t[x] for x in ("e_rsRa", "e_rsRb", "identf", "ident", "sumE", "pair4", "resid", "rows_bf", "diag", "ste")), *k.pair)
         s.finished(s.act, *(t[x] for x in ("squares", "ste", "epsc")), *k.pair)
~~~

The race on resid should go away, because DVE waits for the count that total puts on its last PE matmul, which follows the resid read on PE. The wait closes no cycle. The kernel likely passes; the slot assignment of next_gather was not read and is the remaining doubt.

~~~text
tile_stack_sdxl_openelm_qwen317.py: 42 modules, 1955 lines
Relative error of output 0 in the simulator: 4.930e-03
Relative error of output 1 in the simulator: 6.193e-03
Relative error of output 2 in the simulator: 7.274e-03
1 passed
~~~

## Why

In src/qwen317/intake.py, the changed section calls ffn.total after rms_turn. The PE matmul at src/openelm/ffn.py line 58, which reads resid[:, 0:384], therefore follows the PE instruction counted by m. DVE waited for m, then wrote resid[:, 0:512]; the wait inside total holds ACT, not DVE. The check raised RaceCondition: the write was synchronized with PE through instruction 1150, while the read was 1151. Adding dve.wait(pe) directly before that copy was the sole edit between the failing run and the passing one, which bears out the missing order.

In this section, the DVE overwrite of resid held where its wait on PE covered a count taken after the matmul that reads resid, and failed where that matmul came after the count waited for.

Read before the verdict: src/common/order.py:1-63, src/openelm/plan.py:1-51, src/openelm/hand_over.py:1-36, src/openelm/rows.py:1-30, src/sdxl/ffn.py:14-90, src/openelm/qkv.py:1-73, src/common/quarter.py:1-33, src/openelm/ffn.py:8-62, src/common/banks.py:1-13, src/common/matmul.py:1-34, src/qwen317/intake.py:8-40.
